# Will this change to a Trainium2 kernel pass its check?

The kernel runs 3 model parts in a row (dino, conformer, roberta) on the 8 cores of one Trainium2 chip. It is written with Tile and Bass and kept as a source tree under src/, which a build step joins into one file. The check builds it, runs it in the instruction-level simulator with the race detector on, and compares the outputs with a reference. The source before the change passes.

## The change

~~~diff
--- a/src/roberta/attention.py
+++ b/src/roberta/attention.py
@@ -83,9 +83,7 @@
         mix = self.mix[X, g] = k.areas["small"].tile([P, 256], BF16, "mix")
         rec = k.areas["small"].tile([P, 4], ps.dtype, "rec")
         self.nc.vector.reciprocal(rec[:], ps[:, :, DH])
-        by_head = mix[:].rearrange("p (h e) -> p h e", h=4)
-        divide(self.nc, by_head, ps[:, :, 0:DH], rec[:], self.guard.safe[X][:])
-        self.nc.vector.tensor_tensor(out=by_head, in0=by_head, in1=self.guard.outputs(X, g), op=ALU.add)
+        divide(self.nc, mix[:].rearrange("p (h e) -> p h e", h=4), ps[:, :, 0:DH], rec[:])
         k.release(ps)
     def mix_T(self, X, g):
         k = self.k
@@ -100,6 +98,8 @@
             c = 2 * g + j
             add_bias(self.nc, self.mixT[X][:, c, :], ps[:, j, :], k.bias("b_v", self.layer, c), on_act)
         k.release(ps)
+    def exact(self, X):
+        self.guard.exact(X, self.v, self.mixT[X], lambda c: self.k.bias("b_v", self.layer, c))
     def o_residual(self, X, ch):
         k = self.k
         ps = self.ps["o", X, ch] = k.bank([P, 512])
--- a/src/roberta/guard.py
+++ b/src/roberta/guard.py
@@ -1,8 +1,8 @@
 import concourse.bass as bass
-from src.common.matmul import accumulate, turn_tiles
+from src.common.matmul import accumulate, add_bias, turn_tiles
 from src.common.names import ALU, AXIS, BF16, F32, I32, P
 from src.common.softmax import RowSoftmax
-from src.roberta.config import DH, H, KF, T, half
+from src.roberta.config import DH, H, KF, KO, T, half
 SAFE_SCORE = 60.0
 SCALE = 0.125
 SAFE_NORM = SAFE_SCORE / SCALE
@@ -13,16 +13,14 @@
     nc.vector.memset(k.head_rows[:], 0.0)
     for par in range(2):
         nc.vector.memset(k.head_rows[DH * par : DH * (par + 1), par : par + 1], 1.0)
-    k.exact = keep.tile([P, 2 * H, DH], BF16, "exact")
 class Guard:
     def __init__(self, k, qT, kT):
         self.k, self.nc, self.sources = k, k.nc, (kT, qT)
-        k.nc.gpsimd.memset(k.exact[:], 0.0)
         small = lambda name, X, dtype=F32, rows=P: k.areas["small"].tile([rows, 1], dtype, f"{name}{X}")
-        self.top, self.scale, self.safe = ([small(name, X) for X in range(2)] for name in ("top", "scale", "safe"))
+        self.top, self.scale = ([small(name, X) for X in range(2)] for name in ("top", "scale"))
         self.too_large = [small("too_large", X, BF16) for X in range(2)]
         self.unsafe = [small("unsafe", X, I32, 1) for X in range(2)]
-        self.squares, self.bank = {}, None
+        self.squares, self.bank, self.flag = {}, None, {}
     def square(self, what, X):
         proof = int((what, X) == (QUERIES, 1))
         if proof not in self.squares:
@@ -48,24 +46,24 @@
         found, tensor_scalar = self.bank[:, 64:65], self.nc.vector.tensor_scalar
         tensor_scalar(self.scale[X][:], found, 0.5, SCALE, ALU.is_le, ALU.mult)
         tensor_scalar(self.unsafe[X][:], found[0:1], 0.5, None, ALU.is_gt)
-        tensor_scalar(self.safe[X][:], found, 0.5, None, ALU.is_le)
         self.k.release(self.bank)
         self.bank = None
-    def exact(self, X, v):
+    def load_flag(self, X):
+        self.flag[X] = self.nc.values_load(self.unsafe[X][:], min_val=0, max_val=1)
+    def exact(self, X, v, mixT, bias_of):
         k, nc, tc = self.k, self.nc, self.k.tc
-        flag = nc.values_load(self.unsafe[X][:], min_val=0, max_val=1)
         order = k.banks.free
         k.banks.free = order[::-1]
-        with tc.If(flag > 0):
+        with tc.If(self.flag[X] > 0):
             heads = k.areas["acts"].tile([P, KF, T], BF16, "hT")
             keys, queries = (heads[0:DH, H * i : H * (i + 1), :] for i in range(2))
             for what, to, tokens in ((KEYS, keys, slice(0, T)), (QUERIES, queries, half(X))):
                 for par in range(2):
                     rows = self.sources[what][DH * par : DH * (par + 1), :, tokens]
                     nc.vector.tensor_copy(to[:, par::2, tokens], rows)
-            s, turned, out = k.bank([P, T]), k.bank([P, 2, P], BF16), k.bank([P, DH])
-            both = k.areas["small"].tile([P, 2, T], BF16, "x_prob", bufs=1)
-            prob, probT = both[:, 0, :], both[:, 1, :].rearrange("p (a b) -> p a b", a=2)
+            s, turned, out = k.bank([P, T]), k.bank([P, KO, P], BF16), k.bank([P, DH])
+            tile = lambda name, *shape: k.areas["small"].tile([P, *shape], BF16, f"x_{name}", bufs=1)[:]
+            prob, probT, mix = tile("prob", T), tile("probT", 2, P), tile("mix", H, DH)
             with tc.For_i(0, H) as h:
                 of_head = lambda x: x[:, bass.ds(h, 1), :].rearrange("p o t -> p (o t)")
                 nc.tensor.matmul(s[:], of_head(queries)[:, half(X)], of_head(keys), start=True, stop=True)
@@ -73,15 +71,17 @@
                 soft.find_max()
                 soft.exp(prob)
                 turn_tiles(nc, lambda kc: turned[:, kc, :], lambda kc: prob[:, half(kc)], k.consts.ident[:], range(2))
-                nc.vector.tensor_copy(probT, turned[:])
+                nc.vector.tensor_copy(probT, turned[:, 0:2, :])
                 v_of = lambda kc: v[:, kc, bass.ds(h, 1), 0:DH].rearrange("p o e -> p (o e)")
                 accumulate(nc, out[:], lambda kc: probT[:, kc, :], v_of, range(2))
                 soft.invert()
-                to = k.exact[:].rearrange("p (h x) e -> p h x e", x=2)[:, bass.ds(h, 1), X, :]
-                nc.vector.tensor_scalar_mul(to.rearrange("p o e -> p (o e)"), out[:], soft.inverse[:])
+                nc.vector.tensor_scalar_mul(of_head(mix), out[:], soft.inverse[:])
+            rows = mix.rearrange("p h e -> p (h e)")
+            chunk = lambda c: rows[:, P * c : P * (c + 1)]
+            turn_tiles(nc, lambda c: turned[:, c, :], chunk, k.consts.ident[:], range(KO))
+            for c in range(KO):
+                add_bias(nc, mixT[:, c, :], turned[:, c, :], bias_of(c), False)
             for t in (s, turned, out):
                 k.release(t)
         k.banks.free = order
-    def outputs(self, X, g):
-        return self.k.exact[:].rearrange("p (h x) e -> p h x e", x=2)[:, 4 * g : 4 * g + 4, X, :]
 
--- a/src/roberta/plan.py
+++ b/src/roberta/plan.py
@@ -6,9 +6,9 @@
 from src.roberta.config import D, H, KD, NL, T, VP
 AREAS = (
     Area("x_in", 4),
-    Area("keep", 51),
+    Area("keep", 49),
     Area("raw", 8),
-    Area("small", 10, whole=True, bufs=2),
+    Area("small", 11, whole=True, bufs=2),
     Area("acts", 12),
     Area("probs", 4, bufs=2),
     Area("z", 4, bufs=2),
--- a/src/roberta/stages.py
+++ b/src/roberta/stages.py
@@ -7,20 +7,20 @@
 FIRST = """
     TA0 cA0@a kA0 TA1 cA1@a qA0 kA1 TA2 cA2@a qA1 kA2 TA3 cA3@a columns qA2 kA3 qA3 KeA0@a KeA1@a QeA0 QeA1
     VA0 VA1 TB0 cB0 TB1 cB1@a TB2 cB2 TB3 cB3@a skA VA2 VA3 VeA@a rsA kB0 kB1 kB2 kB3 nkA KeB0@a KeB1@a rsB qB0 qB1
-    qB2 qB3 QeB1 QeB0 skB VB0 nkB VB1 sqA nqA fiA VB2 gaA deA sqB VB3 VeB@a STA0 PA0 STA1 PA1 RA0 RA1 nqB fiB gaB deB
-    exA PVA0 DA0 STB0 PB0 PVA1 DA1 xTA0 xcA0 STB1 PB1 OA10 OA0 xTA1 xcA1 OA11 uA1@a OA1 uA0@a exB
-    RB1 RB0 PVB0 DB0 PVB1 DB1 xTB0 xcB0@a OB10 OB0 xTB1 xcB1@a aA1
-    norm_columns OB11 gelu uB1@a OB1 uB0@a aA0 w16@v gA nA0 z3@A1 z3@A0 tA0 nA1 tA1 eA4@a tA2 eA0 eA6
+    qB2 qB3 QeB1 QeB0 skB VB0 nkB VB1 sqA nqA fiA VB2 gaA deA sqB VB3 VeB STA0 PA0 flA STA1 PA1 RA0 RA1 nqB fiB gaB deB
+    PVA0 DA0 STB0 PB0 flB PVA1 DA1 xTA0 xcA0@a STB1 PB1 xTA1 xcA1 exA OA10 OA11 uA1@a OA0 OA1 uA0@a
+    RB1 RB0 PVB0 DB0 PVB1 DB1 xTB0 xcB0@a xTB1 xcB1@a exB aA1
+    norm_columns OB10 OB11 gelu uB1@a OB0 OB1 uB0@a aA0 w16@v gA nA0 tA0 nA1 tA1 eA4@a tA2 eA0 eA6
     eA1 eA7 eA2 eA3 upA eA5@a yA0 yA1 yA2 geA4 geA5 geA6 geA0 geA1 geA7 yA3 geA12 geA8 geA9 geA2 geA3 geA13
     geA10 geA14 geA15 geA11
 """
 ATTENTION = """
     fuB1 VA0 QA2 QA0 KA2 VA1 KA0 VA2 QA1 KA1 QA3 QeA0@a faB0 faB1 {after_B} fgB@p fnB0 ftB0 fnB1 VA3 ftB1 feB4@a
     KA3 ftB2 frB@p feB5@a KeA1@a feB0 feB1 VB0 feB2 feB3 feB6 feB7 KB2 KB3 VeA KB0 KB1 QeA1 KeB1 KeA0@a KeB0@a
-    VB1 skA sqA nkA nqA VB2 skB nkB fiA VB3 gaA deA VeB@a STA0 PA0 STA1 PA1 RA0 RA1 exA
-    PVA0 DA0 QB0 PVA1 DA1 QB1 QeB0@a xTA0 xcA0 QB2 xTA1 xcA1 QB3 QeB1@a OA0 OA1 uA0@a sqB OA10 nqB OA11 uA1@a
-    fiB gaB deB STB0 PB0 STB1 PB1 RB1 RB0 exB PVB0 DB0 z1 PVB1 aA0 {after_A} DB1 xTB0 xcB0@a OB10 OB0 aA1 gA@p
-    xTB1 xcB1@a OB11 gelu uB1@a OB1 nA0 nA1 {warm} tA0 tA1 tA2 eA0 uB0 eA1 eA6 eA2 eA7 eA4@a eA5@a eA3 upA
+    VB1 skA sqA nkA nqA VB2 skB nkB fiA VB3 gaA deA VeB STA0 PA0 flA STA1 PA1 RA0 RA1
+    PVA0 DA0 QB0 PVA1 DA1 QB1 QeB0@a xTA0 xcA0@a QB2 xTA1 xcA1 QB3 QeB1@a exA OA0 sqB OA1 uA0@a nqB OA10 fiB OA11 uA1@a
+    gaB deB STB0 PB0 flB STB1 PB1 RB1 RB0 PVB0 DB0 z1 PVB1 aA0 {after_A} DB1 xTB0 xcB0@a xTB1 xcB1@a exB aA1 gA@p
+    OB10 OB11 gelu uB1@a OB0 OB1 nA0 nA1 tA0 tA1 tA2 eA0 uB0 eA1 eA6 eA2 eA7 eA4@a eA5@a eA3 upA
     yA0 geA0 geA1 geA2 geA3 yA1 geA4 yA2 geA8 geA9 geA5 geA10 yA3 geA11 geA6 geA7 geA12 geA13 geA14 geA15
 """
 def ffn(k, steps, layer, store):
@@ -66,8 +66,7 @@
             steps(FIRST)
         else:
             k.banks.order()
-            after_B, after_A, warm = ("w16@v", "w16@v", "z3@A0 z2@A1") if layer == 1 else ("w16@v", "w12@v", "z3")
-            steps(ATTENTION.format(after_A=after_A, after_B=after_B, warm=warm))
+            steps(ATTENTION.format(after_A="w16@v" if layer == 1 else "w12@v", after_B="w16@v"))
         if layer < NL - 1:
             ffn(k, steps, layer, store)
         else:
--- a/src/roberta/steps.py
+++ b/src/roberta/steps.py
@@ -62,7 +62,8 @@
             "fi": lambda: att.guard.find(X),
             "ga": lambda: att.guard.gather(X),
             "de": lambda: att.guard.decide(X),
-            "ex": lambda: att.guard.exact(X, att.v),
+            "fl": lambda: att.guard.load_flag(X),
+            "ex": lambda: att.exact(X),
             "ST": lambda: att.probs_mm(X, n),
             "P": lambda: att.probs_exp(X, n),
             "PV": lambda: att.values(X, n),
~~~

## Review

The diff moves the exact path from an added k.exact tile to an overwrite of mixT, and splits the flag load from the If. This look reads src/roberta/attention.py, the first file of the diff, around its hunks: where are mix and mixT made, and who writes and reads them?

~~~text
$ cat -n src/roberta/attention.py | sed -n '50,125p'
50	            for i in range(2):
51	                c = 2 * g + i
52	                add_bias(self.nc, dst[:, c, half(X)], ps[:, i, :], k.bias(bias, self.layer, c), True)
53	        else:
54	            both = spread_inner(k.bias(bias, self.layer, 2 * g, 2), P)
55	            self.nc.vector.tensor_tensor(out=dst[:, cs, half(X)], in0=ps[:], in1=both, op=ALU.add)
56	        k.release(ps)
57	    def probs_mm(self, X, g):
58	        k = self.k
59	        st = self.ps["st", X, g] = k.bank([P, 2, 2, 2, P], n=2)
60	        for pair in range(2):
61	            c = 2 * g + pair
62	            for kc in range(2):
63	                for par in range(2):
64	                    rows = slice(64 * par, 64 * (par + 1))
65	                    keys, queries = self.kT[rows, c, half(kc)], self.qT[rows, c, half(X)]
66	                    k.mm(st[:, par, pair, kc, :], keys, queries, True, True)
67	    def probs_exp(self, X, g):
68	        k, st = self.k, self.ps["st", X, g]
69	        p = self.pT[X, g] = k.areas["probs"].tile([P, 2, 2, 2, P], BF16, "pT")
70	        flat = lambda t: t[:].rearrange("p a b c q -> p (a b c q)")
71	        self.nc.scalar.activation(out=flat(p), in_=flat(st), func=ACTF.Exp, scale=self.guard.scale[X][:])
72	        k.release(st)
73	    def values(self, X, g):
74	        k = self.k
75	        ps = self.ps["pv", X, g] = k.bank([P, 4, VP])
76	        for i in range(4):
77	            pair, par = divmod(i, 2)
78	            for kc in range(2):
79	                v = self.v[:, kc, 4 * g + i, 0 : DH + 1]
80	                k.mm(ps[:, i, 0 : DH + 1], self.pT[X, g][:, par, pair, kc, :], v, kc == 0, kc == 1)
81	    def divide(self, X, g):
82	        k, ps = self.k, self.ps["pv", X, g]
83	        mix = self.mix[X, g] = k.areas["small"].tile([P, 256], BF16, "mix")
84	        rec = k.areas["small"].tile([P, 4], ps.dtype, "rec")
85	        self.nc.vector.reciprocal(rec[:], ps[:, :, DH])
86	        by_head = mix[:].rearrange("p (h e) -> p h e", h=4)
87	        divide(self.nc, by_head, ps[:, :, 0:DH], rec[:], self.guard.safe[X][:])
88	        self.nc.vector.tensor_tensor(out=by_head, in0=by_head, in1=self.guard.outputs(X, g), op=ALU.add)
89	        k.release(ps)
90	    def mix_T(self, X, g):
91	        k = self.k
92	        if X not in self.mixT:
93	            self.mixT[X] = k.areas["small"].tile([P, KO, P], BF16, "mixT")
94	        ps = self.ps["xT", X, g] = k.bank([P, 2, P], BF16)
95	        for j in range(2):
96	            k.transpose(ps[:, j, :], self.mix[X, g][:, P * j : P * (j + 1)])
97	    def mix_T_evac(self, X, g, on_act):
98	        k, ps = self.k, self.ps["xT", X, g]
99	        for j in range(2):
100	            c = 2 * g + j
101	            add_bias(self.nc, self.mixT[X][:, c, :], ps[:, j, :], k.bias("b_v", self.layer, c), on_act)
102	        k.release(ps)
103	    def o_residual(self, X, ch):
104	        k = self.k
105	        ps = self.ps["o", X, ch] = k.bank([P, 512])
106	        k.last_pe = add_rows(self.nc, ps[:], k.consts.half_ident[:], k.res[0, X][:, col(ch)], first=True)
107	    def o_mm(self, X, ch, g):
108	        k, ps, w = self.k, self.ps["o", X, ch], self.k.w[self.layer, "w_o"]
109	        for kk in (2 * g, 2 * g + 1):
110	            k.mm(ps[:], self.mixT[X][:, kk, :], w(kk, col(ch).start, 512), False, kk == KO - 1)
111	    def o_send(self, X, ch, on_act=True):
112	        k, ps = self.k, self.ps["o", X, ch]
113	        copy(self.nc, k.u[0, X][:, col(ch)], ps[:], on_act)
114	        k.release(ps)
115	        send(k, 0, X, ch, k.u[0, X])
~~~

Lines 81-102 of src/roberta/attention.py put mix, rec and mixT into k.areas["small"], with mix_T_evac writing mixT, and 107-110 read it. The diff changes small to 11 and adds bufs=1 tiles there inside the If. The Area name in the plan hunk needs its class; this look reads src/common/arena.py, likely its home: how are whole, bufs and slots placed and freed?

~~~text
$ cat -n src/common/arena.py | sed -n '1,80p'
1	from concourse.tile import free_sbuf_bytes_per_partition
2	from src.common.names import BANK, BANKS, F32, bytes_of
3	GRAIN = 32
4	class Space:
5	    def __init__(self, size):
6	        self.free = [(0, size)]
7	    def take(self, n, high=False):
8	        gaps = reversed(self.free) if high else self.free
9	        gap = next((g for g in gaps if g[1] - g[0] >= n), None)
10	        if gap is None:
11	            return None
12	        first, end = gap
13	        at = end - n if high else first
14	        i = self.free.index(gap)
15	        self.free[i : i + 1] = [g for g in ((first, at), (at + n, end)) if g[0] < g[1]]
16	        return at
17	    def give(self, at, n):
18	        self.free = sorted([*self.free, (at, at + n)])
19	        joined = []
20	        for first, end in self.free:
21	            if joined and joined[-1][1] == first:
22	                joined[-1] = (joined[-1][0], end)
23	            else:
24	                joined.append((first, end))
25	        self.free = joined
26	class Memory:
27	    def __init__(self, pool, size, grain):
28	        self.pool, self.grain, self.space = pool, grain, Space(size)
29	        self.taken = {}
30	        self.tags = 0
31	    def grains(self, n):
32	        return -(-n // self.grain) * self.grain
33	    def take(self, n, who, high=False):
34	        n = self.grains(n)
35	        at = self.space.take(n, high)
36	        if at is None:
37	            raise MemoryError(f"{who} wants {n} bytes; free: {self.space.free}; taken:\n{self.map()}")
38	        self.taken[at] = n, who
39	        return at
40	    def give(self, at):
41	        n, _ = self.taken.pop(at)
42	        self.space.give(at, n)
43	    def map(self):
44	        return "\n".join(f"  {at:6d} {n:6d} {who}" for at, (n, who) in sorted(self.taken.items()))
45	    def place(self, at, shape, dtype, name, bufs=1, tag=None):
46	        self.tags += 1
47	        return self.pool.tile(shape, dtype, name=name, tag=tag or f"{name}.{self.tags}", bufs=bufs, offset=at)
48	class Arena:
49	    def __init__(self, tc, stack):
50	        size = free_sbuf_bytes_per_partition(tc) // GRAIN * GRAIN
51	        self.sbuf = Memory(stack.enter_context(tc.sbuf_pool(name="sbuf", bufs=1)), size, GRAIN)
52	        self.psum = Memory(stack.enter_context(tc.psum_pool(name="psum", bufs=1)), BANK * BANKS, BANK)
53	    def areas(self, layer, *areas):
54	        return {a.name: Lease(self.psum if a.banks else self.sbuf, layer, a) for a in areas}
55	class Area:
56	    def __init__(self, name, kib=0, banks=0, whole=False, bufs=1):
57	        self.name, self.banks, self.whole, self.bufs = name, banks, whole, bufs
58	        self.size = BANK * banks or 1024 * kib
59	class Ring:
60	    def __init__(self, at, size, bufs, tag):
61	        self.at, self.size, self.bufs, self.tag = at, size, bufs, tag
62	class Lease:
63	    def __init__(self, memory, layer, area):
64	        self.memory, self.area, self.name = memory, area, f"{layer} {area.name}"
65	        self.rings, self.used, self.at = {}, 0, None
66	    def tile(self, shape, dtype, name, tag=None, bufs=None):
67	        tag, bufs = tag or name, bufs or self.area.bufs
68	        if tag not in self.rings:
69	            size = self.memory.grains(bytes_of(shape, dtype))
70	            self.memory.tags += 1
71	            self.rings[tag] = Ring(self._take(size * bufs, tag), size, bufs, f"{self.name}.{tag}.{self.memory.tags}")
72	        ring = self.rings[tag]
73	        assert bytes_of(shape, dtype) <= ring.size, f"{name}: larger than the first tile of {ring.tag}"
74	        return self.memory.place(ring.at, shape, dtype, name, ring.bufs, ring.tag)
75	    def _take(self, n, tag):
76	        self.used += n
77	        if self.used > self.area.size:
78	            raise MemoryError(f"{self.name}: {self.used} bytes with {tag}, its plan says {self.area.size}")
79	        if not self.area.whole:
80	            return self.memory.take(n, f"{self.name}.{tag}")
~~~

Lines 81-102 of src/roberta/attention.py showed tiles of small, and src/common/arena.py line 55 defines a class Area, the name in the plan hunk. This look reads the lines below 80 of that file: what do the bank order and the release do?

~~~text
$ cat -n src/common/arena.py | sed -n '81,150p'
81	        if self.at is None:
82	            self.at = self.memory.take(self.area.size, self.name)
83	        return self.at + self.used - n
84	    def end(self, *tags):
85	        if self.area.whole:
86	            assert not tags, "it ends as a whole"
87	            self.memory.give(self.at)
88	            self.rings, self.used, self.at = {}, 0, None
89	            return
90	        for tag in tags or list(self.rings):
91	            ring = self.rings.pop(tag)
92	            self.used -= ring.size * ring.bufs
93	            self.memory.give(ring.at)
94	    def __enter__(self):
95	        return self
96	    def __exit__(self, kind, *_):
97	        if kind is None:
98	            self.end()
99	class BankQueue:
100	    def __init__(self, psum):
101	        self.psum, self.at = psum, psum.take(BANK * BANKS, "banks")
102	        self.free = list(range(BANKS))
103	        self.held = {}
104	    def bank(self, shape, dtype=F32, n=1):
105	        free = self.free
106	        starts = [b for b in free if n == 1 or (b % 2 == 0 and b + 1 in free)]
107	        first = min(starts, key=lambda b: max(free.index(b + i) for i in range(n)))
108	        for i in range(n):
109	            free.remove(first + i)
110	        t = self.psum.place(self.at + BANK * first, shape, dtype, f"b{first}")
111	        self.held[id(t)] = (t, range(first, first + n))
112	        return t
113	    def release(self, t):
114	        self.free.extend(self.held.pop(id(t))[1])
115	    def order(self):
116	        ((_, (held,)),) = self.held.values()
117	        self.free.sort(key=lambda b: (b // 2 != held // 2, b))
118	    def end(self):
119	        assert not self.held
120	        self.psum.give(self.at)
~~~

src/common/arena.py answers: small is one block of 1024*kib bytes, line 78 raises past it, rings take size times bufs from line 71, and a bank's release moves it from held to the free list at line 114. Hazards: small overflow, mixT overwritten by the If without a wait, the early flag register, banks short at exA. From the diff, src/roberta/guard.py: which tiles and engines does exact use?

~~~text
$ cat -n src/roberta/guard.py | sed -n '1,80p'
1	import concourse.bass as bass
2	from src.common.matmul import accumulate, turn_tiles
3	from src.common.names import ALU, AXIS, BF16, F32, I32, P
4	from src.common.softmax import RowSoftmax
5	from src.roberta.config import DH, H, KF, T, half
6	SAFE_SCORE = 60.0
7	SCALE = 0.125
8	SAFE_NORM = SAFE_SCORE / SCALE
9	KEYS, QUERIES = range(2)
10	def place(k):
11	    nc, keep = k.nc, k.areas["keep"]
12	    k.head_rows = keep.tile([P, 2], BF16, "head_rows")
13	    nc.vector.memset(k.head_rows[:], 0.0)
14	    for par in range(2):
15	        nc.vector.memset(k.head_rows[DH * par : DH * (par + 1), par : par + 1], 1.0)
16	    k.exact = keep.tile([P, 2 * H, DH], BF16, "exact")
17	class Guard:
18	    def __init__(self, k, qT, kT):
19	        self.k, self.nc, self.sources = k, k.nc, (kT, qT)
20	        k.nc.gpsimd.memset(k.exact[:], 0.0)
21	        small = lambda name, X, dtype=F32, rows=P: k.areas["small"].tile([rows, 1], dtype, f"{name}{X}")
22	        self.top, self.scale, self.safe = ([small(name, X) for X in range(2)] for name in ("top", "scale", "safe"))
23	        self.too_large = [small("too_large", X, BF16) for X in range(2)]
24	        self.unsafe = [small("unsafe", X, I32, 1) for X in range(2)]
25	        self.squares, self.bank = {}, None
26	    def square(self, what, X):
27	        proof = int((what, X) == (QUERIES, 1))
28	        if proof not in self.squares:
29	            tile = self.k.areas["acts"].tile([P, KF, T], BF16, "hT")
30	            self.squares[proof] = tile[:, 0:8, :].rearrange("p (w c) t -> p w c t", w=2)
31	        x, to = self.sources[what][:, :, half(X)], self.squares[proof][:, what, :, half(X)]
32	        self.nc.vector.tensor_tensor(out=to, in0=x, in1=x, op=ALU.mult)
33	    def norms(self, what, X):
34	        if self.bank is None:
35	            self.bank, self.n = self.k.bank([P, 512]), 0
36	        squares = self.squares[int((what, X) == (QUERIES, 1))]
37	        for c in range(4):
38	            out = self.bank[:, self.n : self.n + 2]
39	            self.n += 2
40	            self.k.mm(out, squares[:, what, c, half(X)], self.k.head_rows[:], True, True)
41	    def find(self, X):
42	        self.nc.vector.reduce_max(out=self.top[X][:], in_=self.bank[:, 0 : self.n], axis=AXIS.X)
43	        others = self.top[0][:] if X else 0.0
44	        self.nc.vector.tensor_scalar(self.too_large[X][:], self.top[X][:], others, SAFE_NORM, ALU.max, ALU.is_gt)
45	    def gather(self, X):
46	        self.k.mm(self.bank[:, 64:65], self.k.consts.ones[:], self.too_large[X][:], True, True)
47	    def decide(self, X):
48	        found, tensor_scalar = self.bank[:, 64:65], self.nc.vector.tensor_scalar
49	        tensor_scalar(self.scale[X][:], found, 0.5, SCALE, ALU.is_le, ALU.mult)
50	        tensor_scalar(self.unsafe[X][:], found[0:1], 0.5, None, ALU.is_gt)
51	        tensor_scalar(self.safe[X][:], found, 0.5, None, ALU.is_le)
52	        self.k.release(self.bank)
53	        self.bank = None
54	    def exact(self, X, v):
55	        k, nc, tc = self.k, self.nc, self.k.tc
56	        flag = nc.values_load(self.unsafe[X][:], min_val=0, max_val=1)
57	        order = k.banks.free
58	        k.banks.free = order[::-1]
59	        with tc.If(flag > 0):
60	            heads = k.areas["acts"].tile([P, KF, T], BF16, "hT")
61	            keys, queries = (heads[0:DH, H * i : H * (i + 1), :] for i in range(2))
62	            for what, to, tokens in ((KEYS, keys, slice(0, T)), (QUERIES, queries, half(X))):
63	                for par in range(2):
64	                    rows = self.sources[what][DH * par : DH * (par + 1), :, tokens]
65	                    nc.vector.tensor_copy(to[:, par::2, tokens], rows)
66	            s, turned, out = k.bank([P, T]), k.bank([P, 2, P], BF16), k.bank([P, DH])
67	            both = k.areas["small"].tile([P, 2, T], BF16, "x_prob", bufs=1)
68	            prob, probT = both[:, 0, :], both[:, 1, :].rearrange("p (a b) -> p a b", a=2)
69	            with tc.For_i(0, H) as h:
70	                of_head = lambda x: x[:, bass.ds(h, 1), :].rearrange("p o t -> p (o t)")
71	                nc.tensor.matmul(s[:], of_head(queries)[:, half(X)], of_head(keys), start=True, stop=True)
72	                soft = RowSoftmax(nc, k.areas["small"], s[:], scale=SCALE)
73	                soft.find_max()
74	                soft.exp(prob)
75	                turn_tiles(nc, lambda kc: turned[:, kc, :], lambda kc: prob[:, half(kc)], k.consts.ident[:], range(2))
76	                nc.vector.tensor_copy(probT, turned[:])
77	                v_of = lambda kc: v[:, kc, bass.ds(h, 1), 0:DH].rearrange("p o e -> p (o e)")
78	                accumulate(nc, out[:], lambda kc: probT[:, kc, :], v_of, range(2))
79	                soft.invert()
80	                to = k.exact[:].rearrange("p (h x) e -> p h x e", x=2)[:, bass.ds(h, 1), X, :]
~~~

src/common/arena.py line 78 raises a MemoryError when the small area exceeds its size, and the diff grows small from 10 to 11 KiB while replacing x_prob by three tiles. For the sum: which places in src/ allocate from areas["small"] or define the dimensions?

~~~text
$ grep -rnE 'areas\["(small|acts)"\]|areas\[.small|"small"|\bsmall\b|"hT"|def (divide|add_bias|turn_tiles|accumulate|copy)\b|^(DH|H|KF|KO|T|P|D|KD|NL|VP|BANK|BANKS)\b.*=|\.safe\b|guard\.exact|guard\.outputs|k\.exact|\.areas\b|bufs=' src
src/dino/down.py:19:    with k.areas["down"] as lease, k.areas["rows_ps"] as turned_ps:
src/dino/down.py:20:        ps = k.areas["down_ps"]
src/dino/down.py:52:    k.areas["mlp"].end()
src/dino/down.py:53:    k.areas["keep"].end()
src/dino/sidejobs.py:36:        self.run(lambda: k.vec.turn(bank, k.consts.ident), lambda: k.vec.store(k.areas["keep"]))
src/dino/config.py:2:T = 1152
src/dino/config.py:4:D = 1536
src/dino/config.py:6:H = 3
src/dino/start.py:13:        k.areas["ln1"] as lease,
src/dino/start.py:14:        k.areas["turned_ps"] as turn_ps,
src/dino/start.py:15:        k.areas["qk_ps"] as qk_ps,
src/dino/start.py:22:    k.areas["x_in"].end()
src/dino/start.py:127:        k.areas["x_in"].end(*(f"xt0_{i}" for i in range(3)), *(f"xt{c}" for c in range(1, NC)), "ln1_row")
src/dino/ln2.py:76:    lease = k.areas["ln2"]
src/dino/ln2.py:78:    bank = lambda i: k.areas["mlp_ps"].tile([P, 512], F32, f"b{i}")
src/dino/guard.py:9:    nc, keep = k.nc, k.areas["keep"]
src/dino/guard.py:16:    k.safe = keep.tile([P, 4], F32, "safe")
src/dino/guard.py:51:        nc.vector.tensor_scalar(out=k.safe[:, 0:3], in0=product, scalar1=SAFE_NORMS, scalar2=None, op0=ALU.is_le)
src/dino/guard.py:52:        nc.vector.tensor_reduce(out=lowest, in_=k.safe[0:1, 0:3], axis=AXIS.X, op=ALU.min)
src/dino/guard.py:54:        nc.vector.tensor_tensor(out=k.safe[:, 3:4], in0=k.safe[:, 0:1], in1=k.safe[:, 1:2], op=ALU.min)
src/dino/guard.py:55:        nc.vector.tensor_scalar_mul(k.scale[:], k.safe[:, 2:4], 0.125)
src/dino/guard.py:103:            unsafe, safe = lease.tile([P, 1], F32, "x_unsafe"), k.safe[:, 3 - h // 2 : 4 - h // 2]
src/dino/plan.py:17:    Area("gates", 4, bufs=3),
src/dino/plan.py:18:    Area("down", 1, bufs=3),
src/dino/plan.py:20:    Area("qk_ps", banks=6, bufs=2),
src/dino/plan.py:23:    Area("down_ps", banks=5, bufs=5),
src/dino/plan.py:24:    Area("rows_ps", banks=2, bufs=2),
src/dino/plan.py:38:        x_in, ins, keep = self.areas["x_in"], self.ins, self.areas["keep"]
src/dino/plan.py:94:        keep, att = self.areas["keep"], self.areas["attention"]
src/dino/plan.py:116:        mlp = self.areas["mlp"]
src/dino/attention.py:107:                pair_normal = sec.normalize(k.safe[:, 3:4], pair_groups(k), True)
src/dino/attention.py:121:        for _ in sec.normalize(k.safe[:, 2:3], head2_groups(k), False):
src/dino/attention.py:138:        done.at(sec.mixed[-1], k.inv, k.mix_exact, k.safe)
src/dino/attention.py:141:    with k.areas["exps"] as lease, k.areas["attention_ps"] as ps:
src/dino/attention.py:146:        with k.areas["exact"] as exact:
src/dino/attention.py:150:    k.areas["attention"].end()
src/dino/ln1.py:12:        rows = lease.tile([P, D], BF16, "rows", bufs=2)
src/dino/gate_up.py:22:    act = k.areas["gates"].tile([P, 2 * TL], F32, "act")
src/dino/gate_up.py:53:        banks = [k.areas["mlp_ps"].tile([P, 512], F32, f"b{b}") for b in (i, i + 1)]
src/dino/gate_up.py:63:        k.areas[name].end()
(158 lines in all)
~~~

The guard shows unsafe written at line 50 and head tiles sharing tag hT with squares at lines 29 and 60. The 40 lines shown were src/dino, so the sum for small was not shown. This look is limited to src/roberta: which allocations lie in small and acts, and what are the dimensions?

~~~text
$ grep -rnE '\["small"\]|Area\(|"hT"|"acts"|\.safe\b|^(T|D|H|DH|KF|KO|KD|NL|VP|T, |D, |H, ).*=|RowSoftmax|bias\(|divide|k\.res\b|safe\[|Attention\(|"(OA?|R|xT|xc|O|u|PV|z|a|fl|w)":' src/roberta
src/roberta/norm.py:11:        self.moments = Moments(k.prog, k.areas["small"], 3, EPS)
src/roberta/norm.py:39:        self.k.res[1 - self.site, self.X] = res
src/roberta/traffic.py:6:DONES = [f"done{X}{ch}" for X in range(2) for ch in range(2)] + ["done13"]
src/roberta/config.py:3:NL = 3
src/roberta/config.py:4:T = 256
src/roberta/config.py:5:TEXTS = 4
src/roberta/config.py:6:D = 1024
src/roberta/config.py:7:H = 8
src/roberta/config.py:8:DH = 64
src/roberta/config.py:9:DL = H * DH
src/roberta/config.py:11:KD, KO, KF = D // P, DL // P, F // P
src/roberta/config.py:12:VP = 66
src/roberta/start.py:25:        k.last_pe = k.vec.make(i, ps[:], k.consts.ident, k.areas["small"])
src/roberta/start.py:28:    res = k.res[0, X] = k.areas["residuals"].tile([P, D], BF16, "res")
src/roberta/guard.py:4:from src.common.softmax import RowSoftmax
src/roberta/guard.py:21:        small = lambda name, X, dtype=F32, rows=P: k.areas["small"].tile([rows, 1], dtype, f"{name}{X}")
src/roberta/guard.py:22:        self.top, self.scale, self.safe = ([small(name, X) for X in range(2)] for name in ("top", "scale", "safe"))
src/roberta/guard.py:29:            tile = self.k.areas["acts"].tile([P, KF, T], BF16, "hT")
src/roberta/guard.py:50:        tensor_scalar(self.unsafe[X][:], found[0:1], 0.5, None, ALU.is_gt)
src/roberta/guard.py:51:        tensor_scalar(self.safe[X][:], found, 0.5, None, ALU.is_le)
src/roberta/guard.py:56:        flag = nc.values_load(self.unsafe[X][:], min_val=0, max_val=1)
src/roberta/guard.py:60:            heads = k.areas["acts"].tile([P, KF, T], BF16, "hT")
src/roberta/guard.py:67:            both = k.areas["small"].tile([P, 2, T], BF16, "x_prob", bufs=1)
src/roberta/guard.py:72:                soft = RowSoftmax(nc, k.areas["small"], s[:], scale=SCALE)
src/roberta/plan.py:8:    Area("x_in", 4),
src/roberta/plan.py:9:    Area("keep", 51),
src/roberta/plan.py:10:    Area("raw", 8),
src/roberta/plan.py:11:    Area("small", 10, whole=True, bufs=2),
src/roberta/plan.py:12:    Area("acts", 12),
src/roberta/plan.py:13:    Area("probs", 4, bufs=2),
src/roberta/plan.py:14:    Area("z", 4, bufs=2),
src/roberta/plan.py:15:    Area("zn", 4, bufs=2),
src/roberta/plan.py:16:    Area("residuals", 6, bufs=3),
src/roberta/plan.py:39:        vectors = [load.on(self.nc.scalar) for load in self.vec.loads(self.areas["small"])]
src/roberta/plan.py:48:    def bias(self, name, layer, c, n=1):
src/roberta/steps.py:13:        self.att, self.ffn = Attention(k, layer), Ffn(k, layer)
src/roberta/steps.py:68:            "PV": lambda: att.values(X, n),
src/roberta/steps.py:69:            "D": lambda: att.divide(X, n),
src/roberta/steps.py:70:            "xT": lambda: att.mix_T(X, n),
src/roberta/steps.py:71:            "xc": lambda: att.mix_T_evac(X, n, on_act),
(59 lines in all)
~~~

src/roberta/guard.py line 80 takes the view of k.exact that the exact path writes, and line 56 loads the flag beside the If, while the diff moves the load earlier. About lib/concourse: where are values_load and the If block defined?

~~~text
$ grep -rnE 'def (values_load|value_load|If|For_i|tile_critical|_enter_if|release_reg|alloc_reg|alloc_register|free_register|new_register)\b' lib/concourse
(library or docs, not printed)
~~~

src/roberta/config.py gives H 8, DH 64, T 256; the Tile If is at lib/concourse/tile_rust.pyi:569 and values_load at bass.py:1939. The list for small was cut, yet the diff adds 1024 bytes and removes the two safe rings. The diff drops an argument of divide: which signatures do divide, add_bias and turn_tiles have?

~~~text
$ grep -rnE 'def (divide|add_bias|turn_tiles|spread_inner)|\bsafe=|safe is|if safe|in1=.*safe|divide\(|add_bias\(|op0=ALU\.add|values_load|tc\.If|tile_critical' src
src/dino/start.py:172:        k.flag = nc.values_load(k.any_unsafe[:], min_val=0, max_val=1)
src/dino/guard.py:54:        nc.vector.tensor_tensor(out=k.safe[:, 3:4], in0=k.safe[:, 0:1], in1=k.safe[:, 1:2], op=ALU.min)
src/dino/guard.py:91:    with tc.If(k.flag > 0):
src/dino/attention.py:48:        def divided(at, acc, mix):
src/dino/attention.py:49:            inst = divide(nc, mix, acc[:, :, 0:E], k.inv[:, at : at + acc.shape[1]], safe)
src/dino/attention.py:86:    with k.tc.tile_critical(name="attention", done=done):
src/dino/gate_up.py:34:                op0=ALU.add,
src/common/norm.py:56:        nc.vector.scalar_tensor_tensor(out=w, in0=t, scalar=-RSQRT_C1, in1=guess, op0=ALU.add, op1=ALU.mult)
src/common/norm.py:58:        nc.vector.scalar_tensor_tensor(out=y, in0=t2, scalar=-3.0 / RSQRT_ALPHA, in1=w, op0=ALU.add, op1=ALU.mult)
src/common/stream.py:80:        with self.tc.tile_critical(name=load.name, done={(sem, 16 * len(copies)): [load.tile]}) as section:
src/common/names.py:19:def spread_inner(ap, n):
src/common/order.py:57:    with layer.tc.tile_critical(name=name, done=done):
src/common/matmul.py:37:def turn_tiles(nc, dst_of, src_of, ident, ks):
src/common/matmul.py:43:def add_bias(nc, out, in_, bias, on_act):
src/common/softmax.py:4:def divide(nc, out, acc, inverse, safe=None):
src/common/softmax.py:6:    if safe is None:
src/roberta/guard.py:56:        flag = nc.values_load(self.unsafe[X][:], min_val=0, max_val=1)
src/roberta/guard.py:59:        with tc.If(flag > 0):
src/roberta/steps.py:69:            "D": lambda: att.divide(X, n),
src/roberta/attention.py:52:                add_bias(self.nc, dst[:, c, half(X)], ps[:, i, :], k.bias(bias, self.layer, c), True)
src/roberta/attention.py:81:    def divide(self, X, g):
src/roberta/attention.py:87:        divide(self.nc, by_head, ps[:, :, 0:DH], rec[:], self.guard.safe[X][:])
src/roberta/attention.py:101:            add_bias(self.nc, self.mixT[X][:, c, :], ps[:, j, :], k.bias("b_v", self.layer, c), on_act)
src/conformer/mlp.py:47:        with c.tc.tile_critical(name=f"{self.name}_down", done=done):
src/conformer/guard.py:43:    flag = nc.values_load(judge.unsafe[:], min_val=0, max_val=1)
src/conformer/guard.py:44:    with tc.If(flag > 0):
src/conformer/conv.py:27:        nc.vector.scalar_tensor_tensor(to, dst[2 + i], bias, th[:, i, :], op0=ALU.add, op1=ALU.mult)
~~~

src/common/softmax.py:4 gives divide a default safe=None, so the dropped argument is legal, and src/dino/start.py:172 loads a flag far from the If at src/dino/guard.py:91. The diff reorders step names in stages.py and adds fl beside ex in src/roberta/steps.py. Which calls do ex, OA10, R, z and w make, and how are they split or ordered?

~~~text
$ cat -n src/roberta/steps.py | sed -n '10,89p'
10	class Steps:
11	    def __init__(self, k, layer, prev):
12	        self.k, self.layer, self.prev = k, layer, prev
13	        self.att, self.ffn = Attention(k, layer), Ffn(k, layer)
14	        self.norms = {}
15	    def norm(self, site, X):
16	        if (site, X) not in self.norms:
17	            self.norms[site, X] = Norm(self.k, site, self.layer, X)
18	        return self.norms[site, X]
19	    def ffn_side(self):
20	        return self if self.ffn.started or self.prev is None else self.prev
21	    def __call__(self, text):
22	        for token in text.split():
23	            self.run(token)
24	    def run(self, token):
25	        k, att, ffn = self.k, self.att, self.ffn
26	        if token in ("exp", "gelu"):
27	            return k.prog.preload(ACTF.Exp if token == "exp" else ACTF.Gelu_apprx_tanh)
28	        if token == "exp_ln":
29	            return k.prog.preload_exp_ln()
30	        if token in ("columns", "norm_columns"):
31	            return make_columns(k, *((0,) if token == "columns" else (1, 2)))
32	        if weights := re.fullmatch(r"w(\d+)(@v)?", token):
33	            behind = k.last_sum if weights.group(2) else k.last_pe
34	            return k.stream.run_kib(256 * int(weights.group(1)), behind=behind, depth=BRISK)
35	        if throwaway := re.fullmatch(r"z(\d+)(?:@(f?)([AB])(\d))?", token):
36	            n, site, half_name, ch = throwaway.groups()
37	            return k.warm(int(n), k.counted[site == "f", "AB".index(half_name), int(ch)] if half_name else None)
38	        token, _, engine = token.partition("@")
39	        on_act = engine == "a"
40	        kind, half_name, index = re.fullmatch(r"([A-Za-z]+?)([AB])(\d*)", token).groups()
41	        X, n = "AB".index(half_name), int(index or 0)
42	        if kind in ("a", "g", "n", "t", "e", "r", "fa", "fg", "fn", "ft", "fe", "fr"):
43	            site = int(kind[0] == "f")
44	            owner = self.ffn_side() if site else self
45	            return self.norm_step(owner.norm(site, X), site, kind[-1], n, on_act, engine)
46	        return {
47	            "T": lambda: turn_input(k, X, n),
48	            "c": lambda: read_input(k, X, n, on_act),
49	            "k": lambda: att.qk_by_k("w_k", X, n),
50	            "q": lambda: att.qk_by_k("w_q", X, n),
51	            "rs": lambda: start_residual(k, X),
52	            "V": lambda: att.v_mm(X, (2 * n, 2 * n + 1)),
53	            "Ve": lambda: att.v_evac(X, on_act),
54	            "K": lambda: att.qk_mm("w_k", X, n),
55	            "Q": lambda: att.qk_mm("w_q", X, n),
56	            "Ke": lambda: att.qk_evac("w_k", X, n, on_act),
57	            "Qe": lambda: att.qk_evac("w_q", X, n, on_act),
58	            "sk": lambda: att.guard.square(KEYS, X),
59	            "sq": lambda: att.guard.square(QUERIES, X),
60	            "nk": lambda: att.guard.norms(KEYS, X),
61	            "nq": lambda: att.guard.norms(QUERIES, X),
62	            "fi": lambda: att.guard.find(X),
63	            "ga": lambda: att.guard.gather(X),
64	            "de": lambda: att.guard.decide(X),
65	            "ex": lambda: att.guard.exact(X, att.v),
66	            "ST": lambda: att.probs_mm(X, n),
67	            "P": lambda: att.probs_exp(X, n),
68	            "PV": lambda: att.values(X, n),
69	            "D": lambda: att.divide(X, n),
70	            "xT": lambda: att.mix_T(X, n),
71	            "xc": lambda: att.mix_T_evac(X, n, on_act),
72	            "R": lambda: att.o_residual(X, n),
73	            "O": lambda: att.o_mm(X, n // 10, n % 10),
74	            "u": lambda: att.o_send(X, n, on_act),
75	            "up": lambda: ffn.up_first(X),
76	            "y": lambda: ffn.up_second(X, n),
77	            "ge": lambda: ffn.gelu_four(X, *divmod(n, 4)),
78	            "dn": lambda: ffn.down_mm(X, n // 10, range(4 * (n % 10), 4 * (n % 10) + 4)),
79	            "DN": lambda: ffn.down_both(X, range(4 * n, 4 * n + 4)),
80	            "fu": lambda: self.ffn_side().ffn.down_send(X, n),
81	        }[kind]()
82	    def norm_step(self, norm, site, kind, n, on_act, engine):
83	        k = self.k
84	        if kind == "e":
85	            return norm.evacuate(n, on_act)
86	        if kind == "r":
87	            return norm.residual(k.nc.gpsimd if engine == "p" else k.nc.vector)
88	        return {
89	            "a": lambda: norm.add(n),
~~~

src/roberta/steps.py line 73 maps O10 to chunk 1, half 0 and O0 to chunk 0, half 0, so the new O order keeps half 0 before half 1 in both chunks; line 37 makes z a warm-up call. The diff splits the load from the If, and values_load is at lib/concourse/bass.py:1939: which engines load, and how long does the register live?

~~~text
$ cat -n lib/concourse/bass.py | sed -n '1936,2005p'
(library or docs, not printed)
~~~

lib/concourse/bass.py lines 1939-1958 show the load running on every engine by default and returning one scalar value; they do not show when its register is freed. The diff puts the write of mixT in the If and its reader on the PE outside. The grep named lib/concourse/tile_rust.pyi:569 for If: what does it say of waits at its start and end?

~~~text
$ cat -n lib/concourse/tile_rust.pyi | sed -n '560,638p'
(library or docs, not printed)
~~~

lib/concourse/tile_rust.pyi lines 569-606 hold the signatures of If and For_i among others, and they do not show how an If orders its writes against a reader after it; that stays open. As the flag and mixT now cross the If of the diff, what do the docs say of waits, registers and tiles around a Tile If?

~~~text
$ grep -rnE 'tc\.If|`If`|\bIf\(|values_load|If block|around an If|not taken|control flow|If/For|branch(es)? (is|are|that|of|on)' docs
(library or docs, not printed)
~~~

The docs answered in part: docs/trainium-docs/programming-models/02-tile.md line 63 says a tile written before an If and used inside keeps its bytes to its end, and line 99 says the If is scheduled as one unit. Waits after an untaken arm were not shown and remain open. Does the check confirm that the moved overwrite of mixT, the early flag and the new small rings hold?

## Verdict

1. The exact result no longer goes through k.exact: the If overwrites mixT after both mix_T_evac writes. Before, divide (attention.py 87-88) masked and added.
2. Order: steps.py 70-73 and the new lists put xc0 and xc1 before ex, and O after it, in both halves. O still runs half 0 before half 1 (attention.py 109-110). Program order is right. The wait of the PE after an untaken If was not read: open, likely covered by Tile tracking mixT.
3. Self-block by 02-tile.md line 63: mixT, v, qT and kT are used inside. The x_ tiles take their own rings (arena.py 68-74), and the hT heads replace squares, which the exact body does not use. Likely no cycle.
4. Memory: x_prob was 2*256*2 = 1024 bytes. Now 512 + 512 + 8*64*2 = 2048, against 1 KiB added; keep drops 16*64*2 = 2048. The whole sum of small and the placement of the larger block were not read: open, likely fits.
5. Flag: fl follows de in both lists; the load runs on all engines by default (bass.py 1942). Register lifetime is open, but dino/start.py 172 with dino/guard.py 91 also separates them.
6. Banks: line 114 returns banks at release; exA needs three beside two residual banks.
7. Signatures: softmax.py 4 allows no safe. The weightiest risk, step 2, likely holds.

Forecast: passes.

## The check

~~~text
tile_stack_dino_conformer_roberta_b.py: 49 modules, 3610 lines
Relative error of output 0 in the simulator: 2.993e-03
Relative error of output 1 in the simulator: 4.664e-03
Relative error of output 2 in the simulator: 7.110e-03
1 passed
~~~

## What the pass rests on

The check answered that the changed kernel passes, with relative errors up to 7.110e-03; it does not show why. The new step fl reads unsafe apart from decide, which writes it, so only the lists in src/roberta/stages.py place it after de. What do the docs say of a tile that is read before any write?

~~~text
$ grep -rnE 'uninitiali[sz]ed|unwritten|never written|before (it is|being|any) writ|not (yet )?written|read before' docs
(library or docs, not printed)
~~~

The diff's FIRST and ATTENTION lists hold the order of deA before flA. How do the lines of src/roberta/stages.py that name flA, flB, deA and deB stand now?

~~~text
$ grep -rnE 'fl[AB]|de[AB]|ex[AB]' src/roberta/stages.py
10:    qB2 qB3 QeB1 QeB0 skB VB0 nkB VB1 sqA nqA fiA VB2 gaA deA sqB VB3 VeB STA0 PA0 flA STA1 PA1 RA0 RA1 nqB fiB gaB deB
11:    PVA0 DA0 STB0 PB0 flB PVA1 DA1 xTA0 xcA0@a STB1 PB1 xTA1 xcA1 exA OA10 OA11 uA1@a OA0 OA1 uA0@a
12:    RB1 RB0 PVB0 DB0 PVB1 DB1 xTB0 xcB0@a xTB1 xcB1@a exB aA1
20:    VB1 skA sqA nkA nqA VB2 skB nkB fiA VB3 gaA deA VeB STA0 PA0 flA STA1 PA1 RA0 RA1
21:    PVA0 DA0 QB0 PVA1 DA1 QB1 QeB0@a xTA0 xcA0@a QB2 xTA1 xcA1 QB3 QeB1@a exA OA0 sqB OA1 uA0@a nqB OA10 fiB OA11 uA1@a
22:    gaB deB STB0 PB0 flB STB1 PB1 RB1 RB0 PVB0 DB0 z1 PVB1 aA0 {after_A} DB1 xTB0 xcB0@a xTB1 xcB1@a exB aA1 gA@p
~~~

src/roberta/stages.py lines 10, 11, 20 and 22 hold deA, deB, flA and flB, with de before fl in both lists; the docs grep pointed only to a PSUM group check and said nothing of unwritten tiles. Do the sources in lib/concourse say what happens when a tile, or its bytes, is read before a write?

~~~text
$ grep -rnE 'uninitiali[sz]ed|unwritten|never written|potentially conflicting|read before|before (it is|any) writ' lib/concourse
(library or docs, not printed)
~~~

The grep pointed to lib/concourse/bass_interp_rust.pyi lines 453-462, where the default check raises on a read of unwritten bytes or of another tensor's bytes; the tile libraries showed no such rule. The patch moves flA directly before deA on line 10 of src/roberta/stages.py. Does the check then stop at the load of unsafe, and with which message?

The order deA before flA guards the flag: decide writes unsafe (src/roberta/guard.py line 50 before the change), and the load now is a step of its own whose place in the list alone puts it after that write. With flA before deA in FIRST, no earlier write through this unsafe tile exists for Tile to make the load wait on. The load then reads bytes that are unwritten or another tensor's, and the If would branch on them. The simulator's read check should stop the kernel with a bad read of unsafe for half A.

~~~diff
--- a/src/roberta/stages.py
+++ b/src/roberta/stages.py
@@ -7,7 +7,7 @@
 FIRST = """
     TA0 cA0@a kA0 TA1 cA1@a qA0 kA1 TA2 cA2@a qA1 kA2 TA3 cA3@a columns qA2 kA3 qA3 KeA0@a KeA1@a QeA0 QeA1
     VA0 VA1 TB0 cB0 TB1 cB1@a TB2 cB2 TB3 cB3@a skA VA2 VA3 VeA@a rsA kB0 kB1 kB2 kB3 nkA KeB0@a KeB1@a rsB qB0 qB1
-    qB2 qB3 QeB1 QeB0 skB VB0 nkB VB1 sqA nqA fiA VB2 gaA deA sqB VB3 VeB STA0 PA0 flA STA1 PA1 RA0 RA1 nqB fiB gaB deB
+    qB2 qB3 QeB1 QeB0 skB VB0 nkB VB1 sqA nqA fiA VB2 gaA flA deA sqB VB3 VeB STA0 PA0 STA1 PA1 RA0 RA1 nqB fiB gaB deB
     PVA0 DA0 STB0 PB0 flB PVA1 DA1 xTA0 xcA0@a STB1 PB1 xTA1 xcA1 exA OA10 OA11 uA1@a OA0 OA1 uA0@a
     RB1 RB0 PVB0 DB0 PVB1 DB1 xTB0 xcB0@a xTB1 xcB1@a exB aA1
     norm_columns OB10 OB11 gelu uB1@a OB0 OB1 uB0@a aA0 w16@v gA nA0 tA0 nA1 tA1 eA4@a tA2 eA0 eA6
~~~

The check should fail with a bad read: the simulator likely reports that the flag load reads uninitialized bytes of unsafe, or bytes potentially conflicting with another tensor, in the first layer of the roberta part.

~~~text
tile_stack_dino_conformer_roberta_b.py: 49 modules, 3610 lines
E   concourse.bass_interp.WorkerFailure: Worker process crashed during simulation: 1 (exit code 1), 2 (exit code 1), 3 (exit code 1), 4 (exit code 1), 5 (exit code 1), 6 (exit code 1), 7 (exit code 1), 8 (exit code 1)
E   Worker 1 raised RuntimeError: Attempt to read data for sbuf tensor unsafe0_18845 (id: 491) accessed memory that's potentially conflicting with
E     - qraw4_11899 (debug: Some(OpDebugInfo(OpDebugInfoData { op_name: None, tensorizer_id: None, filename: Some("tile_stack_dino_conformer_roberta_b.py"), lineno: Some(325), bass_funcname: Some("common_arena__Memory.place"), kernel_name: Some("test_tile_stack_dino_conformer_roberta_b:timed_kernel"), 
E    [len(self.mem_ids) = 813]
E   caused by RuntimeError: in instruction I-19077: OpDebugInfo(OpDebugInfoData { op_name: None, tensorizer_id: None, filename: Some("tile_stack_dino_conformer_roberta_b.py"), lineno: Some(3011), bass_funcname: Some("roberta_guard__Guard.load_flag"), kernel_name: Some("test_tile_stack_dino_conformer_roberta_b:timed_kernel"), 
E   (The other workers' errors are in this exception's `raised`, and on stderr.)
1 failed
~~~

## Why

In the changed src/roberta/stages.py, deA stands before flA and deB before flB, in FIRST and in ATTENTION. Guard.decide writes the tile unsafe, and the separate step load_flag reads it. The kernel passed with this order. With flA moved directly before deA in FIRST, worker 1 raised in load_flag: the read of unsafe0 met memory potentially conflicting with another tensor, qraw4. That run bears out the order for half A in FIRST alone. The lists also put exact's overwrite of mixT after both xc steps and before the O steps, but no run isolates that or whether an If was taken.

To carry away: with each flag load listed after the decide step that writes unsafe, inside ex or as its own step, the kernel passed; with flA ahead of deA in FIRST it failed with a bad read.

Read before the verdict: src/roberta/attention.py:50-125, src/common/arena.py:1-80, src/common/arena.py:81-150, src/roberta/guard.py:1-80, src/roberta/steps.py:10-89, lib/concourse/bass.py:1936-2005, lib/concourse/tile_rust.pyi:560-638.
